# Will this change to a Trainium2 kernel pass its check?

The kernel runs 3 model parts in a row (gemma1b, dsv2, olmo1) on the 8 cores of one Trainium2 chip. It is written with Tile and Bass and kept as a source tree under src/, which a build step joins into one file. The check builds it, runs it in the instruction-level simulator with the race detector on, and compares the outputs with a reference. The source before the change passes.

## The change

~~~diff
--- a/src/dsv2/out.py
+++ b/src/dsv2/out.py
@@ -31,7 +31,7 @@
         t = mm(k, k.banks.acc(bank, 128, 1), sb["x2_sq"][:, m, _cols(g)], sb["ones"][:, 0:1], m == 0, m == 1, mark=m == 1)
     k.dve.wait(t)
     a = k.banks.free[bank] = copy(k.dve, sb["xg_src"].bitcast(F32)[:, g, 128:129], k.banks.acc(bank, 128, 1))
-    before = [k.m["y0b", 2], k.m["y0_rows", 2].read] if g else []
+    before = [k.m["y0b", 2]] if g else []
     k.m["xg", g] = k.exchange.gather(sb[f"xg{g}"].bitcast(I32)[:], sb["xg_src"].bitcast(I32)[:, g, :], "R p c -> S p R c", after=[a, k.m["xg_src", g], *before])
 def token_scales(k, g, bank):
     sb = k.sb
--- a/src/schedule.py
+++ b/src/schedule.py
@@ -69,7 +69,6 @@
     attend.softmax(k, (2, 3))
     qkv.values(k, 2)
     turn_x.own_x(k, 6)
-    inputs.load_down(k, 0, 2, k.pe.last)
     attend.turn_probs(k, 0, 4)
     attend.turn_probs(k, 1, 5)
     attend.mix(k, 7)
@@ -85,9 +84,9 @@
     act_tables.use(k, "gelu")
 def stream_for_dsv2(k):
     done = [k.m["x1", 2], k.m["y_attn"]]
-    d_inputs.load_tiles(k, "w_q", 4, 10, k.m["hT", 0])
-    inputs.load_down(k, 2, 7)
-    d_inputs.load_tiles(k, "w_q", 10, 16)
+    inputs.load_down(k, 0, 3, k.m["hT", 0])
+    inputs.load_down(k, 3, 7)
+    d_inputs.load_tiles(k, "w_q", 4, 16)
     d_inputs.load_tiles(k, "w_lift", 0, 4)
     d_inputs.load_tiles(k, "w_o", 0, 16)
     d_inputs.pad(k, done)
@@ -105,11 +104,12 @@
             fold.fold_tile(k, "wkv", i)
     for j in range(7):
         up(1, j)
-        if j > 1:
-            fold.fold_tile(k, "wq", 2 * j - 4), fold.fold_tile(k, "wq", min(2 * j - 3, 8))
-    gemma1b_down(k, 0, (4, 5, 6))
-    act_tables.use(k, "exp")
-    gemma1b_down(k, 1, (7, 4, 5))
+    act_tables.use(k, "exp")
+    for n, bank in enumerate((4, 5, 6, 7, 4, 5)):
+        mlp.down_part(k, n // 3, n % 3, bank, n % 3 == 1)
+        for i in {0: (0, 1), 1: (2, 3), 3: (4, 5), 4: (6, 7)}.get(n, ()):
+            fold.fold_tile(k, "wq", i)
+    fold.fold_tile(k, "wq", 8)
     fold.fold_lift(k)
     late(0), late(1), late(2)
     finish.start(k, 0, 7)
@@ -156,7 +156,6 @@
     project.latents(k, 1, 4)
     project.rotate_keys(k, 1, 3)
     queries(k, 1, (5, 6, 7))
-    finish.rows(k, 1, (0, 1))
     lift_half(k, 0, (4, 5, 2, 3))
     d_attend.scores(k, 0, 0, 6)
     d_attend.scores(k, 0, 1, 7)
@@ -178,7 +177,6 @@
     d_attend.turn_probs(k, 1, 1, 3)
     d_attend.mix(k, 1, 0, 6)
     d_attend.mix(k, 1, 1, 7)
-    finish.rows(k, 2, (0, 1))
     turn_keys(k, (2, 3), 1, 2, 3)
     d_out.w_o(k, 0, 4)
     d_out.residual(k, 0, 4)
@@ -190,15 +188,14 @@
     d_out.residual(k, 1, 5)
     turn_keys(k, (6, 7), 5)
     d_out.send(k, 1, 1)
-    turn_keys(k, (6, 7), 6, 7)
+    finish.rows(k, 1, (2, 3))
     o_project.prepare(k)
     d_mlp.zero_rows(k)
 def stream_for_olmo1(k):
     for i in range(3):
         for k0 in (0, 8):
             o_inputs.load_projection(k, i, k0, k0 + 8, ())
-    for part in (2, 3, 4):
-        o_inputs.load_values(k, part, k.m["keys read", part] if part < 4 else k.m["y0_rows", 2].read)
+    o_inputs.load_values(k, 2, k.m["keys read", 2])
 def dsv2_mlp_and_olmo1(k):
     up = lambda g, j: d_mlp.up_tile(k, g, j, UP[j % 2])
     def down(g, *quads, banks=(0, 1, 2, 3)):
@@ -211,13 +208,16 @@
     d_mlp.act(k, 0)
     up(1, 0)
     down(0, 0, 1, 2, 3, banks=(4, 5, 6, 7))
+    turn_keys(k, (4, 5), 6, 7)
+    o_inputs.load_values(k, 3, k.m["keys read", 3])
+    up(1, 1)
     turn_keys(k, (4, 5), 8, 9)
-    up(1, 1)
-    turn_keys(k, (4, 5), 10, 11)
     up(1, 2)
     d_mlp.finish(k, 0, 6)
     o_project.send(k)
+    finish.rows(k, 2, (4, 5))
     up(1, 3)
+    turn_keys(k, (6, 7), 10, 11)
     for part in (0, 1):
         o_inputs.load_values(k, part, k.m["keys read", part + 4])
     o_inputs.load_wo(k, k.m["y1b", 0])
@@ -233,6 +233,7 @@
         o_project.project(k, i, 5)
     o_project.token_scales(k, 4)
     down(1, 2, 3)
+    o_inputs.load_values(k, 4, k.m["y0_rows", 2].read)
     o_inputs.load_values(k, 5, k.m["d_y", 1].read)
     o_project.rotate(k, 4, 5)
     up(2, 1)
~~~

## Review

The diff reorders src/schedule.py: load_down moves, finish.rows for groups 1 and 2 move later with new banks, turn_keys calls shift, and out.py drops a wait on the read of y0_rows 2. Which calls stand around each hunk in the first half of src/schedule.py, and which of them come between the old and new places?

~~~text
$ cat -n src/schedule.py | sed -n '60,139p'
60	    qkv.turn_rotated(k, "k", 2, 0)
61	    qkv.rotate(k, "q", 1, 0)
62	    qkv.turn_rotated(k, "q", 0, 1)
63	    qkv.values(k, 1)
64	    qkv.project(k, "v", 2)
65	    inputs.load_up(k, "w_up", 6, 9, k.pe.last)
66	    attend.scores(k, 0, 2)
67	    qkv.turn_rotated(k, "q", 1, 0)
68	    attend.scores(k, 1, 3)
69	    attend.softmax(k, (2, 3))
70	    qkv.values(k, 2)
71	    turn_x.own_x(k, 6)
72	    inputs.load_down(k, 0, 2, k.pe.last)
73	    attend.turn_probs(k, 0, 4)
74	    attend.turn_probs(k, 1, 5)
75	    attend.mix(k, 7)
76	def gemma1b_out(k):
77	    consts.turn_gains(k, 6)
78	    fold.turn_tables(k, 7)
79	    warm(k, 8, 5)
80	    d_inputs.load_kv(k, [k.m["mix"], k.m["kr", "q", 1], k.m["xo"]])
81	    d_inputs.load_tiles(k, "w_q", 0, 4)
82	    out.w_o(k, 0)
83	    for g in range(3):
84	        out.residual(k, g, (1, 6, 7)[g], 0)
85	    act_tables.use(k, "gelu")
86	def stream_for_dsv2(k):
87	    done = [k.m["x1", 2], k.m["y_attn"]]
88	    d_inputs.load_tiles(k, "w_q", 4, 10, k.m["hT", 0])
89	    inputs.load_down(k, 2, 7)
90	    d_inputs.load_tiles(k, "w_q", 10, 16)
91	    d_inputs.load_tiles(k, "w_lift", 0, 4)
92	    d_inputs.load_tiles(k, "w_o", 0, 16)
93	    d_inputs.pad(k, done)
94	    d_inputs.load_up(k, "gate", 0, 4, done)
95	UP = ((0, 2), (1, 3))
96	def gemma1b_down(k, g, banks=(0, 1, 2)):
97	    for c in range(3):
98	        mlp.down_part(k, g, c, banks[c], c == 1)
99	def gemma1b_mlp(k):
100	    up = lambda g, j: mlp.up_tile(k, g, j, UP[j % 2])
101	    late = lambda j: mlp.late_tile(k, 2, j, UP[j % 2])
102	    for j in range(7):
103	        up(0, j)
104	        for i in {1: (0, 1), 2: (2, 3), 3: (4, 5), 4: (6, 7), 5: (8,)}.get(j, ()):
105	            fold.fold_tile(k, "wkv", i)
106	    for j in range(7):
107	        up(1, j)
108	        if j > 1:
109	            fold.fold_tile(k, "wq", 2 * j - 4), fold.fold_tile(k, "wq", min(2 * j - 3, 8))
110	    gemma1b_down(k, 0, (4, 5, 6))
111	    act_tables.use(k, "exp")
112	    gemma1b_down(k, 1, (7, 4, 5))
113	    fold.fold_lift(k)
114	    late(0), late(1), late(2)
115	    finish.start(k, 0, 7)
116	    late(3)
117	    finish.end(k, 0, 4)
118	    late(4)
119	    finish.send(k, 0, 5)
120	    finish.start(k, 1, 6)
121	    late(5)
122	    finish.end(k, 1, 7)
123	    late(6)
124	    finish.send(k, 1, 4)
125	    act_tables.use(k, "gelu")
126	    mlp.late_act(k, 2)
127	    act_tables.use(k, "exp")
128	def queries(k, g, banks):
129	    for part, bank in zip((2, 0, 1), banks):
130	        project.query_tile(k, g, part, bank)
131	    project.rotate_queries(k, g, banks[0])
132	def lift_half(k, g, banks):
133	    a, b, c, d = banks
134	    lift.latent_squares(k, g)
135	    lift.keys(k, g, 0, a)
136	    lift.keys(k, g, 1, b)
137	    lift.latent_scales(k, g, c)
138	    lift.values(k, g, d)
139	    lift.scale_keys(k, g, 0, a)
~~~

These lines show the old load_down at lines 72 and 89, and the old fold order at lines 106-112, but nothing of finish.rows yet. From the hunks at 156 to 233: what stands around finish.rows, turn_keys and load_values in the later half, and in which order do banks and calls follow?

~~~text
$ cat -n src/schedule.py | sed -n '140,219p'
140	    lift.scale_keys(k, g, 1, b)
141	def turn_keys(k, banks, *halves):
142	    for n in halves:
143	        o_keys.turn_half(k, n // 2, n % 2, banks[n % 2], n % 2 == 1)
144	def stream_for_mlp(k):
145	    for name, first in (("gate", 4), ("up", 0)):
146	        for k0 in range(first, 16, 4):
147	            d_inputs.load_up(k, name, k0, k0 + 4, k.m["yr", 0])
148	    d_inputs.load_down(k, k.m["folded"])
149	    k.m["kT free"] = k.m["up done", 2]
150	def dsv2_attention(k):
151	    project.latents(k, 0, 4)
152	    project.rotate_keys(k, 0, 3)
153	    queries(k, 0, (5, 6, 7))
154	    gemma1b_down(k, 2)
155	    finish.rows(k, 0, (3, 4))
156	    project.latents(k, 1, 4)
157	    project.rotate_keys(k, 1, 3)
158	    queries(k, 1, (5, 6, 7))
159	    finish.rows(k, 1, (0, 1))
160	    lift_half(k, 0, (4, 5, 2, 3))
161	    d_attend.scores(k, 0, 0, 6)
162	    d_attend.scores(k, 0, 1, 7)
163	    d_attend.softmax(k, 0, (6, 7))
164	    lift_half(k, 1, (4, 5, 0, 1))
165	    for chunk, free in ((0, k.m["query", 1, 1]), (1, k.m["query", 1, 1]), (2, [k.m["kn", 1, 1], k.m["d_v", 1]])):
166	        o_inputs.load_keys(k, chunk, free)
167	    d_attend.turn_probs(k, 0, 0, 2)
168	    d_attend.turn_probs(k, 0, 1, 3)
169	    d_attend.mix(k, 0, 0, 6)
170	    d_attend.mix(k, 0, 1, 7)
171	    d_attend.scores(k, 1, 0, 4)
172	    d_attend.scores(k, 1, 1, 5)
173	    d_attend.softmax(k, 1, (4, 5))
174	    turn_keys(k, (0, 1), 0)
175	    finish.start(k, 2, 0)
176	    finish.end(k, 2, 1)
177	    d_attend.turn_probs(k, 1, 0, 2)
178	    d_attend.turn_probs(k, 1, 1, 3)
179	    d_attend.mix(k, 1, 0, 6)
180	    d_attend.mix(k, 1, 1, 7)
181	    finish.rows(k, 2, (0, 1))
182	    turn_keys(k, (2, 3), 1, 2, 3)
183	    d_out.w_o(k, 0, 4)
184	    d_out.residual(k, 0, 4)
185	    turn_keys(k, (6, 7), 4)
186	    d_out.send(k, 0, 0)
187	    d_out.w_o(k, 1, 5)
188	    for chunk in (3, 4, 5):
189	        o_inputs.load_keys(k, chunk, k.m["d_out", 1] if chunk == 3 else k.m["keys read", chunk - 4])
190	    d_out.residual(k, 1, 5)
191	    turn_keys(k, (6, 7), 5)
192	    d_out.send(k, 1, 1)
193	    turn_keys(k, (6, 7), 6, 7)
194	    o_project.prepare(k)
195	    d_mlp.zero_rows(k)
196	def stream_for_olmo1(k):
197	    for i in range(3):
198	        for k0 in (0, 8):
199	            o_inputs.load_projection(k, i, k0, k0 + 8, ())
200	    for part in (2, 3, 4):
201	        o_inputs.load_values(k, part, k.m["keys read", part] if part < 4 else k.m["y0_rows", 2].read)
202	def dsv2_mlp_and_olmo1(k):
203	    up = lambda g, j: d_mlp.up_tile(k, g, j, UP[j % 2])
204	    def down(g, *quads, banks=(0, 1, 2, 3)):
205	        for n in quads:
206	            d_mlp.down(k, g, n // 2, n % 2, banks[n], n % 2 == 1)
207	    d_out.token_scales(k, 0, 5)
208	    act_tables.use(k, "silu")
209	    for j in range(6):
210	        up(0, j)
211	    d_mlp.act(k, 0)
212	    up(1, 0)
213	    down(0, 0, 1, 2, 3, banks=(4, 5, 6, 7))
214	    turn_keys(k, (4, 5), 8, 9)
215	    up(1, 1)
216	    turn_keys(k, (4, 5), 10, 11)
217	    up(1, 2)
218	    d_mlp.finish(k, 0, 6)
219	    o_project.send(k)
~~~

These lines place finish.rows for group 1 at line 159 and group 2 at line 181, and o_inputs.load_values at line 201 with waits on keys read and the read of y0_rows 2. What does finish.rows in src/gemma1b/finish.py, the module the diff calls, write, read and publish, and on which engine and queue does it run?

~~~text
$ cat -n src/gemma1b/finish.py | sed -n '1,60p'
1	from src.common.kit import ALU, F32, I32
2	from src.common.norms import squares, token_scale
3	from src.common.ops import act_copy, tt, turn
4	from src.gemma1b.config import EACH, KT
5	from src.gemma1b.mlp import total
6	from src.gemma1b.out import norm_end, norm_start, own
7	def start(k, g, bank):
8	    y, ready = total(k, g, bank)
9	    k.banks.free[bank] = norm_start(k, g, y, ready, k.g["g_m2"])
10	def y0_of(k, g):
11	    return k.sb[f"yr_src{g}"][:, 0:9, :]
12	def end(k, g, bank):
13	    sb, y = k.sb, y0_of(k, g)
14	    a = norm_end(k, g, bank)
15	    k.dve.wait(a)
16	    k.m["y0b", g] = k.m["norm free", g % 2] = tt(k.dve, y, sb[f"yg{g % 2}"][:], sb["x1"][:, :, own(g)], ALU.add)
17	    if g < 2:
18	        k.m["y0 sq", g] = squares(k, y, k.m["y0b", g], sb[f"nsq{g % 2}"][:])
19	def send(k, g, bank):
20	    sb, src = k.sb, k.sb[f"yr_src{g}"]
21	    ones = [sb["twos"][:] if kt < 7 else sb["ones"][:] for kt in range(KT)]
22	    ready = [k.m["y0 sq", g], k.m["twos"]]
23	    scale = src.bitcast(F32)[:].rearrange("p a b -> p (a b)")[:, 72:88]
24	    a = k.m["norm free", g % 2] = token_scale(k, sb[f"nsq{g % 2}"][:], ready, scale, 2048, bank, ones)
25	    k.m["yr", g] = k.exchange.gather(sb[f"yr{g}"].bitcast(I32)[:].rearrange("p r a b -> p r (a b)"), src.bitcast(I32)[:].rearrange("p a b -> p (a b)"),
26	                                      "R p f -> S p R f", after=[a, k.m["y0b", g]])
27	def rows(k, g, banks):
28	    sb, done, before = k.sb, [], k.m.get("y0 read")
29	    k.pe.wait(k.m["y0b", g])
30	    for b, k0, k1 in ((banks[0], 0, 5), (banks[1], 5, 9)):
31	        k.pe.wait(k.banks.free[b])
32	        for kt in range(k0, k1):
33	            t = turn(k, k.banks.turn(b, EACH, 128, 128 * (kt - k0)), y0_of(k, g)[:, kt, :], k.c["ident"], mark=kt == k1 - 1)
34	        k.act.wait(t, before)
35	        e = k.banks.free[b] = act_copy(k, sb["y0_tok"][:, 128 * k0 : 128 * k1], k.banks.turn(b, EACH, 128 * (k1 - k0)))
36	        done.append(e)
37	    k.m["y0_rows", g] = k.exchange.gather(k.out_rows[g][:, :, :], sb["y0_tok"][:], "R p f -> S R p f", after=done)
38	    k.m["y0 read"] = k.m["y0_rows", g].read
~~~

Lines 27-38 show PE turning yr_src tiles after y0b, ACT copying into y0_tok after y0 read, and a gather from y0_tok whose mark becomes y0_rows and whose read becomes y0 read; so yr_src1 and yr_src2 are read later than before and y0_tok lives longer. Where in src/ are yr_src, y0_tok, xg, y0_rows, y0b and y0 read set, placed or used?

~~~text
$ grep -rnE 'yr_src|y0_tok|y0_rows|"y0b"|"y0 read"|"xg|xg\{|xg_src|"keys read"|"folded"' src
src/olmo1/keys.py:8:    k.m["keys read", chunk] = t
src/main.py:22:    k.out_rows = [nc.dram_tensor(f"y0_rows{g}", [8, 16, 1152], BF, addr_space="Shared") for g in range(3)]
src/gemma1b/plan.py:21:        at = row("D", at, (f"h_src{g}", [128, KT, EACH], BF), (f"yr_src{g}", [128, KT + 2, EACH], BF))
src/gemma1b/plan.py:22:    at = row("D", at, ("y0_tok", [16, 1152], BF))
src/gemma1b/finish.py:11:    return k.sb[f"yr_src{g}"][:, 0:9, :]
src/gemma1b/finish.py:16:    k.m["y0b", g] = k.m["norm free", g % 2] = tt(k.dve, y, sb[f"yg{g % 2}"][:], sb["x1"][:, :, own(g)], ALU.add)
src/gemma1b/finish.py:18:        k.m["y0 sq", g] = squares(k, y, k.m["y0b", g], sb[f"nsq{g % 2}"][:])
src/gemma1b/finish.py:20:    sb, src = k.sb, k.sb[f"yr_src{g}"]
src/gemma1b/finish.py:26:                                      "R p f -> S p R f", after=[a, k.m["y0b", g]])
src/gemma1b/finish.py:28:    sb, done, before = k.sb, [], k.m.get("y0 read")
src/gemma1b/finish.py:29:    k.pe.wait(k.m["y0b", g])
src/gemma1b/finish.py:35:        e = k.banks.free[b] = act_copy(k, sb["y0_tok"][:, 128 * k0 : 128 * k1], k.banks.turn(b, EACH, 128 * (k1 - k0)))
src/gemma1b/finish.py:37:    k.m["y0_rows", g] = k.exchange.gather(k.out_rows[g][:, :, :], sb["y0_tok"][:], "R p f -> S R p f", after=done)
src/gemma1b/finish.py:38:    k.m["y0 read"] = k.m["y0_rows", g].read
src/schedule.py:148:    d_inputs.load_down(k, k.m["folded"])
src/schedule.py:189:        o_inputs.load_keys(k, chunk, k.m["d_out", 1] if chunk == 3 else k.m["keys read", chunk - 4])
src/schedule.py:201:        o_inputs.load_values(k, part, k.m["keys read", part] if part < 4 else k.m["y0_rows", 2].read)
src/schedule.py:222:        o_inputs.load_values(k, part, k.m["keys read", part + 4])
src/schedule.py:256:    for name, arrival in (("y0_rows0", k.m["y0_rows", 0]), ("y0_rows1", k.m["y0_rows", 1]), ("y0_rows2", k.m["y0_rows", 2]), ("y1_all0", k.m["y1_rows", 0])):
src/dsv2/mlp.py:6:    k.pe.wait(k.m["d_pad"], k.m[w], k.m["xg", h], k.banks.free[bank])
src/dsv2/mlp.py:8:        t = mm(k, k.banks.acc(bank, 128, n), k.sb[w][:, FF * kt + h0 : FF * kt + h0 + 128], k.sb[f"xg{h}"][:, kt // 2, 128 * (kt % 2) + c0 : 128 * (kt % 2) + c0 + n],
src/dsv2/plan.py:21:    row("D", 17408, ("xg1", [128, 8, 258], BF), ("d_prob1", [128, 2, 256], F32))
src/dsv2/plan.py:22:    row("D", 27136, ("xg0", [128, 8, 258], BF), ("xg_src", [128, 2, 258], BF))
src/dsv2/fold.py:13:    dve.wait(k.m.get(f"d_{what}_raw"), k.m.get(("loaded", f"d_{what}_raw")), k.m["gains"], k.m.get("folded"))
src/dsv2/fold.py:22:    k.m["folded"] = k.m[f"d_{what}"] = a
src/dsv2/fold.py:42:    k.m["folded"] = t
src/dsv2/attend.py:32:        k.m["d_mix", g] = k.exchange.gather(sb[f"d_mix{g}"][:], sb["d_mix_src"][:], "R p h t -> S p R h t", after=[e, k.m["y0b", 2] if g else None])
src/dsv2/out.py:24:    e = tt(dve, sb["xg_src"][:, g, 0:256].rearrange("p (m t) -> p m t", m=2), sb["x2"][:, :, _cols(g)], over_tokens(k.g["d_m"], 128), ALU.mult)
src/dsv2/out.py:25:    k.m["xg_src", g] = e
src/dsv2/out.py:33:    a = k.banks.free[bank] = copy(k.dve, sb["xg_src"].bitcast(F32)[:, g, 128:129], k.banks.acc(bank, 128, 1))
src/dsv2/out.py:34:    before = [k.m["y0b", 2], k.m["y0_rows", 2].read] if g else []
src/dsv2/out.py:35:    k.m["xg", g] = k.exchange.gather(sb[f"xg{g}"].bitcast(I32)[:], sb["xg_src"].bitcast(I32)[:, g, :], "R p c -> S p R c", after=[a, k.m["xg_src", g], *before])
src/dsv2/out.py:39:    k.dve.wait(k.m["xg", g])
src/dsv2/out.py:40:    parts = sb[f"xg{g}"].bitcast(F32)[:, :, 128:129].rearrange("p r c -> p c r")
~~~

The grep points to src/gemma1b/plan.py lines 21-22 for yr_src and y0_tok in row D, and src/dsv2/plan.py lines 21-22 for xg1 at 17408 and xg_src. At which offsets do yr_src1, yr_src2 and y0_tok lie, where does w_down sit, and which other tiles could fall on those bytes?

~~~text
$ cat -n src/gemma1b/plan.py | sed -n '1,60p'
1	from src.common.kit import BF, F32
2	from src.gemma1b.config import EACH, FF, GROUPS, KT, OWN, PAD
3	BLOCK = 8704
4	def place(k):
5	    row = k.sb.row
6	    row("A", 0, ("x_tok", [128, 3, 1152], BF), ("xT", [128, 9, 384], BF), ("w_k", [128, 9, 256], BF), ("w_v", [128, 9, 256], BF),
7	        ("w_q", [128, 9, 256], BF), ("w_o", [128, 8, 1152], BF))
8	    row("B", 0, ("w_gate", [128, KT * FF + PAD], BF), ("w_up", [128, KT * FF + PAD], BF), ("w_down", [128, 7, 1152], BF))
9	    row("C", 22656, ("junk", [128, 3, 1152], BF), ("x48", [48, 1152], BF))
10	    at = row("D", 0, ("mask", [128, 2, 384], BF), ("cos", [128, 3, 128], BF), ("sin", [128, 3, 128], BF), ("head_gains", [1, 512], BF),
11	             ("ck", [128, 3, 256], F32), ("sk", [128, 3, 256], F32), ("cq", [128, 2, 256], F32), ("sq", [128, 2, 256], F32),
12	             ("kT", [128, 2, 384], BF), ("qT", [128, 2, 192], BF), ("v", [128, 3, 256], BF), ("t1", [128, 2, 256], F32),
13	             ("t2", [128, 2, 256], F32), ("kr", [128, 2, 256], BF), ("prob", [128, 2, 384], F32), ("probn", [128, 2, 384], BF),
14	             ("probT", [128, 3, 192], BF))
15	    at = row("D", at, ("mix_src", [128, 8, 2, 24], BF), ("mix", [128, 8, 2, 24], BF), ("cos_q", [128, 2, 128], BF), ("sin_q", [128, 2, 128], BF))
16	    assert at <= 32768
17	    at = row("D", 32768, ("xo", [128, KT, OWN], BF), ("x1", [128, KT, OWN], F32))
18	    for slot in (0, 1):
19	        at = row("D", at, (f"nsq{slot}", [128, KT, EACH], BF), (f"yg{slot}", [128, KT, EACH], F32), (f"x1g{slot}", [128, KT, EACH], F32))
20	    for g in range(GROUPS):
21	        at = row("D", at, (f"h_src{g}", [128, KT, EACH], BF), (f"yr_src{g}", [128, KT + 2, EACH], BF))
22	    at = row("D", at, ("y0_tok", [16, 1152], BF))
23	    assert at <= 43712
24	    for g in range(GROUPS):
25	        row("D", BLOCK * g, (f"hT{g}", [128, 8, KT, EACH], BF), (f"hid{g}", [128, 7, 128], BF), (f"y_src{g}", [128, 8, KT, EACH], BF),
26	            (f"y_dst{g}", [128, 8, KT, EACH], BF))
27	    row("D", BLOCK * 2 + 2304 + 1792, ("gate2", [128, 7, 128], BF))
28	    row("D", BLOCK * GROUPS, ("act1", [128, 2, 128], BF))
~~~

Lines 17-22 place xo and x1 in row D from 32768 on, then nsq, yg and x1g, then h_src and yr_src, then y0_tok; lines 25-26 put group 2 at twice 8704, which is 17408, the start of xg1. Line 8 puts w_down in row B after w_gate and w_up. Which tiles does src/dsv2/plan.py, which the grep named for xg1, place on those row D and row B bytes?

~~~text
$ cat -n src/dsv2/plan.py | sed -n '1,50p'
1	from src.common.kit import BF, F32
2	from src.dsv2.config import FF, GROUPS, PAD
3	def place(k):
4	    row = k.sb.row
5	    row("C", 0, ("d_wq", [128, 9, 384], BF), ("d_wkv", [128, 9, 192], BF), ("d_lift", [128, 4, 512], BF), ("d_wo", [128, 16, 256], BF),
6	        ("d_down", [128, 6, 2048], BF))
7	    row("C", 27264, ("d_wq_raw", [128, 16, 384], BF), ("d_wkv_raw", [128, 16, 192], BF))
8	    row("A", 0, ("d_gate", [128, 16 * FF + PAD], BF), ("d_up", [128, 16 * FF + PAD], BF))
9	    at = row("D", 43712, *((f"yr{h}", [128, 8, 11, 16], BF) for h in (0, 1)),
10	             *((f"kvT{h}", [128, 512], BF) for h in (0, 1)), *((f"kv_src{h}", [128, 64], BF) for h in (0, 1)),
11	             *((f"k_raw{h}", [128, 128], BF) for h in (0, 1)))
12	    at = row("D", at, ("qn", [128, 2, 256], BF), ("q_raw", [128, 256], BF), ("q_rot", [128, 256], BF), ("d_t1", [128, 128], F32),
13	        ("d_t2", [128, 128], F32), ("d_cosT", [128, 256], BF), ("d_sinT", [128, 256], BF), ("d_mix_src", [128, 2, 128], BF),
14	        ("k_rot", [128, 256], BF), ("kn", [128, 2, 256], BF), ("fold", [128, 384], F32))
15	    assert k.sb.at["fold"] == 58304 and at <= 60096
16	    row("D", 60096, ("x2", [128, 2, 256], F32))
17	    row("D", 0, ("lat_sq0", [128, 4, 128], BF), ("lat_r0", [128, 128], F32), ("d_prob0", [128, 2, 128], F32), ("d_probn0", [128, 2, 128], BF),
18	        ("d_probT0", [128, 2, 128], BF), ("d_v", [128, 2, 256], BF), ("d_mix0", [128, 8, 2, 128], BF))
19	    row("D", 8704, ("lat_sq1", [128, 4, 128], BF), ("lat_r1", [128, 128], F32), ("d_probn1", [128, 2, 256], BF), ("d_probT1", [128, 2, 256], BF))
20	    row("D", 13312, ("d_mix1", [128, 8, 2, 128], BF))
21	    row("D", 17408, ("xg1", [128, 8, 258], BF), ("d_prob1", [128, 2, 256], F32))
22	    row("D", 27136, ("xg0", [128, 8, 258], BF), ("xg_src", [128, 2, 258], BF))
23	    row("D", 12288, ("x2_sq", [128, 2, 256], BF))
24	    row("D", 0, ("r2", [128, 256], F32), ("d_a", [128, 6, 128], BF))
25	    row("D", 3584, ("y1_tok", [128, 2, 256], BF), *((f"d_hid{g}", [128, 6, n], BF) for g, (_, n) in enumerate(GROUPS)), ("y1b", [128, 2, 256], BF))
26	    row("D", 8704, *((f"d_y_src{g}", [128, 8, 2, n], BF) for g, (_, n) in enumerate(GROUPS)))
27	    for g, place_ in enumerate((58560, 43712, 32768)):
28	        row("D", place_, (f"d_y_dst{g}", [128, 8, 2, GROUPS[g][1]], BF))
29	    row("B", 24576, ("y1_all0", [128, 8, 256], BF), ("y1_all1", [128, 8, 256], BF))
~~~

Lines 9-28 put d_y_dst2 at 32768, xg1 and d_prob1 from 17408 on, xg0 and xg_src from 27136 on; the last two do not reach y0_tok. No row B w_down neighbour appeared here beside y1_all at line 29. Which lines of src/olmo1 place row tiles in D and B, keys and values above all?

~~~text
$ grep -rnE 'row\(|at = |GROUPS.*=|^(EACH|OWN|KT|FF|PAD) ?=|EACH,|def load_|def turn_half|def (gather|dma|own|alloc|take|load)\(|k\.(sp|pool|act|pe|dve)\.(dma|load)|banks.free\[' src/olmo1
src/olmo1/inputs.py:3:def load_keys(k, chunk, after):
src/olmo1/inputs.py:6:def load_projection(k, i, k0, k1, after):
src/olmo1/inputs.py:9:def load_values(k, part, after):
src/olmo1/inputs.py:13:def load_wo(k, after):
src/olmo1/project.py:18:    k.m["o_c"] = k.banks.free[bank] = tt(k.dve, sb["o_c"][:], y, over_tiles(mean, 16), ALU.subtract)
src/olmo1/project.py:24:    k.pe.wait(k.m["o_cg"], k.m["o_w", i], k.banks.free[bank] if i == 0 else None)
src/olmo1/project.py:33:    k.m["o_scale"] = k.banks.free[bank] = rsqrt(k, scale[:], scale[:], var, 1.0, sb["eps"][:])
src/olmo1/project.py:39:    k.m["o_vT"] = k.banks.free[qkv_bank] = tt(dve, sb["o_vT"][:].rearrange("p (h b) -> p h b", h=2), qkv[:, 4:6, :], over_tiles(sb["o_scale"][:], 2), ALU.mult)
src/olmo1/project.py:40:    k.pe.wait(a, k.m["o_rot"], k.banks.free[bank])
src/olmo1/project.py:46:    k.m["o_qxk"] = k.banks.free[bank] = tt(dve, sb["o_qxk"][:], sb["o_q"][:], rot[:, 96:192], ALU.mult)
src/olmo1/plan.py:4:    row("B", 0, ("o_kT", [128, 96, 128], BF), ("o_w", [128, 16, 768], BF))
src/olmo1/plan.py:5:    row("B", 24576 + 8192, ("y2_all", [48, 8, 256], BF))
src/olmo1/plan.py:6:    row("C", 0, ("o_keys", [128, 4, 16, 128], BF))
src/olmo1/plan.py:7:    at = row("C", 0, ("o_v0", [128, 64, 128], BF), ("y1T", [128, 8, 2, 48], BF), ("o_c", [128, 16, 48], BF), ("o_sq", [128, 16, 48], BF),
src/olmo1/plan.py:10:    row("D", 36864, ("o_v1", [128, 16, 128], BF))
src/olmo1/plan.py:11:    at = row("D", 46272, ("o_v2", [128, 16, 128], BF), ("o_wo", [128, 16, 256], BF))
src/olmo1/plan.py:13:    at = row("D", 40960, ("o_e", [96, 128], F32), ("o_p", [96, 128], BF), ("o_pT", [128, 96], BF), ("o_qk", [128, 4, 48], BF),
src/olmo1/plan.py:16:    row("D", 25600, ("o_cg", [128, 16, 48], BF))
src/olmo1/plan.py:17:    row("D", 31232, ("o_s", [128, 96], F32))
src/olmo1/attend.py:5:    k.pe.wait(k.m["o_q"], k.m["o_kT"], k.banks.free[bank] if first == 0 else None)
src/olmo1/attend.py:11:    a = k.banks.free[s_bank] = copy(k.dve, sb["o_s"][:], k.banks.acc(s_bank, 128, PAIRS))
src/olmo1/attend.py:12:    k.pe.wait(k.m["o_qxk"], k.m["ones_f"], k.banks.free[new_bank])
src/olmo1/attend.py:14:    k.pe.wait(a, k.m["ident_f"], k.banks.free[bank])
src/olmo1/attend.py:29:    k.banks.free[bank] = k.banks.free[new_bank] = a
src/olmo1/attend.py:39:    k.pe.wait(k.m["o_p"], k.banks.free[bank])
src/olmo1/attend.py:42:    k.m["o_pT"] = k.banks.free[bank] = copy(k.dve, sb["o_pT"][:], k.banks.turn(bank, 128, PAIRS))
src/olmo1/attend.py:43:    k.pe.wait(k.m["o_w_new"], k.banks.free[new_bank])
src/olmo1/attend.py:47:    k.m["o_new v"] = k.banks.free[new_bank] = tt(k.dve, sb["o_qxk"][:], sb["o_vT"][:], w, ALU.mult)
src/olmo1/attend.py:50:    k.pe.wait(k.m["o_pT"], k.m["o_v"], k.banks.free[bank] if first == 0 else None)
src/olmo1/attend.py:56:        a = k.banks.free[bank] = tt(k.dve, sb["o_q"][:], out, sb["o_qxk"][:], ALU.add)
src/olmo1/out.py:5:    k.pe.wait(k.m["o_mix"], k.m["o_wo"], k.banks.free[bank])
src/olmo1/out.py:11:    k.m["y2b"] = k.banks.free[bank] = tt(k.dve, y2[:], out, sb["y1b"][:, :, 0:48], ALU.add)
src/olmo1/out.py:14:    k.pe.wait(k.m["y2b"], k.banks.free[bank])
src/olmo1/out.py:18:    a = k.banks.free[bank] = copy(k.dve, tok[:], k.banks.turn(bank, 48, 256))
src/olmo1/keys.py:3:def turn_half(k, chunk, part, bank, on_act):
src/olmo1/keys.py:5:    k.pe.wait(k.m["keys", chunk], k.banks.free[bank])
src/olmo1/keys.py:13:    e = k.banks.free[bank] = act_copy(k, out, src) if on_act else copy(k.dve, out, src)
~~~

The grep points to src/olmo1/plan.py: o_v1 at 36864 of row D and a run of tiles from 40960 beginning with o_e, o_p, o_pT and o_qk, both near y0_tok; o_kT, o_w and o_keys lie in rows B and C. Which tiles stand from 40960 on?

~~~text
$ cat -n src/olmo1/plan.py | sed -n '1,20p'
1	from src.common.kit import BF, F32
2	def place(k):
3	    row = k.sb.row
4	    row("B", 0, ("o_kT", [128, 96, 128], BF), ("o_w", [128, 16, 768], BF))
5	    row("B", 24576 + 8192, ("y2_all", [48, 8, 256], BF))
6	    row("C", 0, ("o_keys", [128, 4, 16, 128], BF))
7	    at = row("C", 0, ("o_v0", [128, 64, 128], BF), ("y1T", [128, 8, 2, 48], BF), ("o_c", [128, 16, 48], BF), ("o_sq", [128, 16, 48], BF),
8	             ("o_mix", [128, 8, 2, 48], BF))
9	    assert at <= 22656
10	    row("D", 36864, ("o_v1", [128, 16, 128], BF))
11	    at = row("D", 46272, ("o_v2", [128, 16, 128], BF), ("o_wo", [128, 16, 256], BF))
12	    assert at == 58560
13	    at = row("D", 40960, ("o_e", [96, 128], F32), ("o_p", [96, 128], BF), ("o_pT", [128, 96], BF), ("o_qk", [128, 4, 48], BF),
14	             ("o_vT", [128, 96], F32), ("o_q", [128, 96], BF), ("o_qxk", [128, 96], F32))
15	    assert at <= 43712
16	    row("D", 25600, ("o_cg", [128, 16, 48], BF))
17	    row("D", 31232, ("o_s", [128, 96], F32))
~~~

Lines 13-14 run from 40960: o_e 512, o_p 256, o_pT 192, o_qk 384, so o_qk spans 41920 to 42304 and o_vT 42304 to 42688, near y0_tok. In src/olmo1/project.py, which the grep listed as writing o_vT at line 39, which engines write o_qk and o_vT, and behind which waits?

~~~text
$ cat -n src/olmo1/project.py | sed -n '1,56p'
1	from src.common.kit import ALU, BF, F32
2	from src.common.norms import column_sums, over_tiles, over_tokens, squares
3	from src.common.ops import copy, mm, rsqrt, stt, ts, tt
4	def prepare(k):
5	    sb, dve = k.sb, k.dve
6	    temp = sb.tiny("o_rot_t", [128, 128], F32)
7	    dve.wait(k.m["consts"], k.m["gains"])
8	    a = ts(dve, temp[:], k.c["ident"], k.g["cos"], ALU.mult)
9	    dve.wait(a)
10	    k.m["o_rot"] = stt(dve, sb.tiny("o_rot", [128, 128], BF)[:], k.c["swap128"], k.g["sin"], temp[:], ALU.mult, ALU.add)
11	    k.m["ones_f"] = k.pool.done(k.nc.gpsimd.memset(sb.tiny("ones_f", [128, 1], F32)[:], 1.0))
12	def send(k):
13	    k.m["y1T"] = k.exchange.gather(k.sb["y1T"][:], k.sb["y1b"][:, :, 0:48], "R p m t -> S p R m t", after=[k.m["y1b", 0]])
14	def center(k, bank):
15	    sb, y = k.sb, k.sb["y1T"][:].rearrange("p r m t -> p (r m) t")
16	    mean, t = column_sums(k, bank, [y[:, j, :] for j in range(16)], sb["over2048"][:], [k.m["y1T"], k.m["over2048"]])
17	    k.dve.wait(k.m["y1T"], t)
18	    k.m["o_c"] = k.banks.free[bank] = tt(k.dve, sb["o_c"][:], y, over_tiles(mean, 16), ALU.subtract)
19	    k.dve.wait(k.m["o_c"])
20	    k.m["o_cg"] = tt(k.dve, sb["o_cg"][:], sb["o_c"][:], over_tokens(k.g["o_a"], 48), ALU.mult)
21	    k.m["o_sq"] = squares(k, sb["o_c"][:], k.m["o_c"], sb["o_sq"][:])
22	def project(k, i, bank):
23	    out = k.banks.acc(bank, 128, 288).rearrange("p (t b) -> p t b", t=6)
24	    k.pe.wait(k.m["o_cg"], k.m["o_w", i], k.banks.free[bank] if i == 0 else None)
25	    for part in (2 * i, 2 * i + 1):
26	        for j in range(16):
27	            k.m["o_qkv"] = mm(k, out[:, part, :], k.sb["o_w"][:, j, 128 * part : 128 * part + 128], k.sb["o_cg"][:, j, :], j == 0, j == 15, mark=j == 15)
28	def token_scales(k, bank):
29	    sb = k.sb
30	    scale = sb.tiny("o_scale", [128, 48], F32)
31	    var, t = column_sums(k, bank, [sb["o_sq"][:, j, :] for j in range(16)], sb["over2048"][:], [k.m["o_sq"]])
32	    k.act.wait(t)
33	    k.m["o_scale"] = k.banks.free[bank] = rsqrt(k, scale[:], scale[:], var, 1.0, sb["eps"][:])
34	def rotate(k, bank, qkv_bank):
35	    sb, dve = k.sb, k.dve
36	    qkv = k.banks.acc(qkv_bank, 128, 288).rearrange("p (t b) -> p t b", t=6)
37	    dve.wait(k.m["o_qkv"], k.m["o_scale"])
38	    a = tt(dve, sb["o_qk"][:], qkv[:, 0:4, :], over_tiles(sb["o_scale"][:], 4), ALU.mult)
39	    k.m["o_vT"] = k.banks.free[qkv_bank] = tt(dve, sb["o_vT"][:].rearrange("p (h b) -> p h b", h=2), qkv[:, 4:6, :], over_tiles(sb["o_scale"][:], 2), ALU.mult)
40	    k.pe.wait(a, k.m["o_rot"], k.banks.free[bank])
41	    rot = k.banks.acc(bank, 128, 192)
42	    t = mm(k, rot, sb["o_rot"][:], sb["o_qk"][:].rearrange("p a b -> p (a b)"), True, True, mark=True)
43	    dve.wait(t)
44	    k.m["o_q"] = copy(dve, sb["o_q"][:], rot[:, 0:96])
45	    dve.wait(k.m["o_q"])
46	    k.m["o_qxk"] = k.banks.free[bank] = tt(dve, sb["o_qxk"][:], sb["o_q"][:], rot[:, 96:192], ALU.mult)
~~~

DVE writes o_qk at line 38 and o_vT at line 39 after a wait at line 37 that names o_qkv and o_scale; neither names y0_rows, so the y0_tok gather read is a candidate loser. From the diff's last hunk, near line 233: which calls come before o_project.rotate, and does one of them wait on y0_rows 2, its read or a later gather?

~~~text
$ cat -n src/schedule.py | sed -n '207,266p'
207	    d_out.token_scales(k, 0, 5)
208	    act_tables.use(k, "silu")
209	    for j in range(6):
210	        up(0, j)
211	    d_mlp.act(k, 0)
212	    up(1, 0)
213	    down(0, 0, 1, 2, 3, banks=(4, 5, 6, 7))
214	    turn_keys(k, (4, 5), 8, 9)
215	    up(1, 1)
216	    turn_keys(k, (4, 5), 10, 11)
217	    up(1, 2)
218	    d_mlp.finish(k, 0, 6)
219	    o_project.send(k)
220	    up(1, 3)
221	    for part in (0, 1):
222	        o_inputs.load_values(k, part, k.m["keys read", part + 4])
223	    o_inputs.load_wo(k, k.m["y1b", 0])
224	    up(1, 4)
225	    up(1, 5)
226	    d_mlp.act(k, 1)
227	    act_tables.use(k, "exp")
228	    o_project.center(k, 4)
229	    d_out.token_scales(k, 1, 5)
230	    up(2, 0)
231	    down(1, 0, 1)
232	    for i in range(3):
233	        o_project.project(k, i, 5)
234	    o_project.token_scales(k, 4)
235	    down(1, 2, 3)
236	    o_inputs.load_values(k, 5, k.m["d_y", 1].read)
237	    o_project.rotate(k, 4, 5)
238	    up(2, 1)
239	    o_attend.scores(k, 0, 96, 4)
240	    up(2, 2)
241	    o_attend.turn_scores(k, 4, 5, 6)
242	    up(2, 3)
243	    o_attend.softmax(k, 5, 6)
244	    d_mlp.finish(k, 1, 7)
245	    rows.rows(k, 0, 7)
246	    up(2, 4)
247	    o_attend.turn_probs(k, 5, 6)
248	    o_attend.mix(k, 0, 96, 4)
249	    up(2, 5)
250	    act_tables.use(k, "silu")
251	    d_mlp.act(k, 2)
252	    o_out.w_o(k, 4)
253	    down(2, 0)
254	    o_out.rows(k, 5)
255	    down(2, 1, 2, 3)
256	    for name, arrival in (("y0_rows0", k.m["y0_rows", 0]), ("y0_rows1", k.m["y0_rows", 1]), ("y0_rows2", k.m["y0_rows", 2]), ("y1_all0", k.m["y1_rows", 0])):
257	        k.finished.output(k.sp, name, arrival)
258	    d_mlp.finish(k, 2, 6)
259	    rows.rows(k, 1, 5)
260	def run(k):
261	    gemma1b_attention(k)
262	    gemma1b_out(k)
263	    stream_for_dsv2(k)
264	    gemma1b_mlp(k)
265	    stream_for_mlp(k)
266	    dsv2_attention(k)
~~~

Lines 220-237 name no wait on y0_rows 2 or its read before o_project.rotate; the diff puts load_values 4, which names that read, ahead of load_values 5 and rotate, and the outputs come at line 256. What do gather of k.exchange and its read property use as engine, queue and semaphore?

~~~text
$ grep -rnE 'def gather|class |\.read\b|def wait|wait_ge|then_inc|def (row|place|free|done|load)\(|dma_start|remote|sem_clear|barrier' src/common
src/common/finished.py:1:class Finished:
src/common/finished.py:9:        lane.eng.nop().then_inc(sem, 1)
src/common/finished.py:12:            lane.eng.nop().then_inc(self.sem, 1)
src/common/finished.py:13:    def done(self):
src/common/kit.py:14:class Kit:
src/common/arena.py:5:class Arena:
src/common/arena.py:27:    def row(self, zone, at, *items):
src/common/banks.py:2:class Banks:
src/common/stream.py:4:class Stream:
src/common/stream.py:8:    def load(self, out, in_, after=()):
src/common/stream.py:15:        sp.eng.dma_start(out=out, in_=in_).then_inc(self.ring[slot], 16)
src/common/lanes.py:1:class Mark:
src/common/lanes.py:4:class Lane:
src/common/lanes.py:9:    def done(self, inst):
src/common/lanes.py:10:        inst.then_inc(self.sem, 1)
src/common/lanes.py:14:    def wait(self, *marks):
src/common/lanes.py:20:            self.eng.wait_ge(sem, value)
src/common/consts.py:24:class Batch:
src/common/consts.py:27:    def load(self, out, in_):
src/common/consts.py:28:        self.lane.eng.dma_start(out=out, in_=in_).then_inc(self.sem, 16)
src/common/exchange.py:4:class Exchange:
src/common/exchange.py:13:        trigger = pool.eng.remote_dma_broadcast_einops(out, in_, remote_sem=arrived, local_sem=read, **word)
src/common/exchange.py:14:        mark = Mark(arrived, trigger.ins.remote_sem_inc())
src/common/exchange.py:15:        mark.read = Mark(read, pool.eng.remote_dma_broadcast_local_sem_inc)
src/common/exchange.py:17:        self.all_read.append(mark.read)
src/common/exchange.py:25:    def gather(self, out, in_, word, after=()):
~~~

The grep points to src/common/exchange.py lines 13-25: a gather is triggered on pool as a remote broadcast with separate arrived and read semaphores. Does gather itself wait for an earlier or its own read on pool, which could order o_project.rotate after the y0_tok read without a named wait?

~~~text
$ cat -n src/common/exchange.py | sed -n '1,40p'
1	from concourse import mybir
2	from src.common.lanes import Mark
3	F32 = mybir.dt.float32
4	class Exchange:
5	    def __init__(self, k):
6	        self.k, self.sends = k, 0
7	        self.all_read = []
8	    def _send(self, after, out, in_, **word):
9	        pool = self.k.pool
10	        pool.wait(after)
11	        n, self.sends = self.sends, self.sends + 1
12	        arrived, read = self.k.tc.alloc_semaphore(f"arrived{n}"), self.k.tc.alloc_semaphore(f"read{n}")
13	        trigger = pool.eng.remote_dma_broadcast_einops(out, in_, remote_sem=arrived, local_sem=read, **word)
14	        mark = Mark(arrived, trigger.ins.remote_sem_inc())
15	        mark.read = Mark(read, pool.eng.remote_dma_broadcast_local_sem_inc)
16	        mark.ready = after
17	        self.all_read.append(mark.read)
18	        return mark
19	    def prime(self):
20	        sb = self.k.sb
21	        if "prime_src" not in sb.tensors:
22	            self.k.m["prime_src"] = self.k.pool.done(self.k.nc.gpsimd.memset(sb.tiny("prime_src", [128, 2], F32)[:], 0.0))
23	        landing = sb.tiny(f"prime{self.sends}", [128, 8, 2], F32)
24	        self.all_read.append(self.gather(landing[:], sb["prime_src"][:], "R p c -> S p R c", after=[self.k.m["prime_src"]]))
25	    def gather(self, out, in_, word, after=()):
26	        return self._send(after, out, in_, repeat=word)
27	    def scatter(self, out, in_, word, after=()):
28	        return self._send(after, out, in_, rearrange=word)
~~~

Gather does not wait for an earlier or its own read: src/common/exchange.py lines 8-18 wait for the after marks, then trigger a broadcast with a new read semaphore. So y0_tok, at 40160 to 42464 by plan.py lines 17-22, meets o_qk at 41920 to 42304 with no wait found. Does the check on the changed kernel report that pair, or some other fault?

## Verdict

1. The change moves finish.rows for group 2 behind o_project.send, and drops its read from the xg1 gather (src/dsv2/out.py:34); load_values 4 still takes it.
2. Row D: 32768 + xo 864 + x1 1728 + two slots of 1440 + three groups of 640 = 40160, the start of y0_tok (2304 bytes, to 42464; gemma1b/plan.py:17-22). o_v1 (36864 to 40960) overlaps it, and load_values 4 likely fills it behind the read.
3. o_qk follows o_e 512, o_p 256, o_pT 192 from 40960: 41920 to 42304. o_vT starts at 42304 (olmo1/plan.py:13-14). Both overlap y0_tok.
4. Before: the xg1 gather waited for the read, and DVE waits for xg1 (out.py:39) in token_scales 1 before rotate, so DVE came after it.
5. Now: rotate (olmo1/project.py:37-39) waits for o_qkv and o_scale. Beside the load_values 4 that the diff adds, schedule.py:220-237 and project.py name no wait on y0_rows 2. The gather is only triggered on pool, with its own read semaphore (exchange.py:8-18). DVE can write while the DMA reads: this risk weighs most and likely fires.
6. Closed: values 0, 1 and 3 still follow the keys read marks of chunks 4, 5 and 3. xg1 lies at 17408 to 21536, away from y0_tok.
7. Open: the w_down and w_q load order, the down_part and fold interleaving, and xg1 against group 2 tiles on other cores; each likely holds.

Forecast: data race.

## The check

~~~text
tile_stack_gemma1b_dsv2_olmo1.py: 42 modules, 1576 lines
E   concourse.bass_interp.WorkerRaceCondition: Worker process crashed during simulation: 1 (exit code 1), 2 (exit code 1), 3 (exit code 1), 4 (exit code 1), 5 (exit code 1), 6 (exit code 1), 7 (exit code 1), 8 (exit code 1)
E   Worker 1 raised bass_rust.RaceCondition: Single-core race (core 0)
E   WRITE(timed_kernel/o_qk_231) without proper synchronization with prior op READ(timed_kernel/y0_tok_140) that updates read20 to 16, but this WRITE only waited on read20 >= 0. The prior op reads the source of core 0's remote-DMA group 20: 1 of 8 directions arrived; core 0 semaphore 168: arrival value 28, this WRITE is ordered after 0 (semaphore values counted in increments since the start of the program).
E   Prior Instruction I-3095 :  PL RemoteDMABroadcastHostgenTriggerAnt wait:S[lane_act]>=124 out=[dt.bfloat16@y0_rows2_set:[[1, 1], [1, 147456]]] in=[dt.bfloat16@timed_kernel/y0_tok_140_set:[[1152, 16], [1, 1152]]] contiguous_bytes=2304 remote_sem=168 remote_sem_name=arrived20 local_sem_update=SyncUpdate(sync_type='semaphore', id=169, ant_name='read20', update_mode='sem-add-imm', update_value=16, update_reg=None) src_stride_d=0 src_stride_i=262144 src_stride_j=0 dst_stride_s=36864 dst_stride_i=2304 dst_stride_j=0 dim_i=16 dim_j=1 dst_shared=True cce=0 cce_dtype=0 replica_group_size=8 port_peer_only=False  layer=timed_kernel
E   Current Instruction I-3560 : DVE TensorTensor wait:S[lane_act]>=133 out=[dt.bfloat16@timed_kernel/o_qk_231_set:[[192, 128], [1, 192]]] in=[dt.float32@bank5_set:[[512, 128], [1, 192]], dt.float32@timed_kernel/o_scale_3476_set:[[48, 128], [0, 4], [1, 48]]] op=AluOpType.mult  update:S[lane_dve]++1 layer=timed_kernel
E   Prior READ AP: PhysicalAccessPattern(ap=[[1152, 16], [1, 1152]], offset=0, dtype=dt.bfloat16, dynamic_ap_info=None, memref='timed_kernel/y0_tok_140', memsetref='timed_kernel/y0_tok_140_set', shape_register=None, bass_ap=None)
E   Current WRITE AP: PhysicalAccessPattern(ap=[[192, 128], [1, 192]], offset=0, dtype=dt.bfloat16, dynamic_ap_info=None, memref='timed_kernel/o_qk_231', memsetref='timed_kernel/o_qk_231_set', shape_register=None, bass_ap=None)
E   Shadow view of prior READ:1139
E   Shadow view of current WRITE:2098
E   Prior Instruction Traceback:
E     File "test_sim_stack_gemma1b_dsv2_olmo1.py", line 1161, in test_tile_stack_gemma1b_dsv2_olmo1
E       _rtest()
E     File "test_sim_stack_gemma1b_dsv2_olmo1.py", line 867, in test_tile_stack_gemma1b_dsv2_olmo1
E       _ret = tile_stack_gemma1b_dsv2_olmo1_kernel(tc, ins, outs)
E     File "src/main.py:25, in tile_stack_gemma1b_dsv2_olmo1_kernel
E       schedule__run(k)
E     File "src/schedule.py:269, in schedule__run
E       schedule__dsv2_mlp_and_olmo1(k)
E     File "src/schedule.py:218, in schedule__dsv2_mlp_and_olmo1
E       gemma1b_finish__rows(k, 2, (4, 5))
E     File "src/gemma1b/finish.py:37, in gemma1b_finish__rows
E       k.m["y0_rows", g] = k.exchange.gather(k.out_rows[g][:, :, :], sb["y0_tok"][:], "R p f -> S R p f", after=done)
E     File "src/common/exchange.py:26, in gather
E       return self._send(after, out, in_, repeat=word)
E     File "src/common/exchange.py:13, in _send
E       trigger = pool.eng.remote_dma_broadcast_einops(out, in_, remote_sem=arrived, local_sem=read, **word)
E     File "concourse/bass.py", line 830, in remote_dma_broadcast_einops
E   Current Instruction Traceback:
E     File "test_sim_stack_gemma1b_dsv2_olmo1.py", line 1161, in test_tile_stack_gemma1b_dsv2_olmo1
E       _rtest()
E     File "test_sim_stack_gemma1b_dsv2_olmo1.py", line 867, in test_tile_stack_gemma1b_dsv2_olmo1
E       _ret = tile_stack_gemma1b_dsv2_olmo1_kernel(tc, ins, outs)
E     File "src/main.py:25, in tile_stack_gemma1b_dsv2_olmo1_kernel
E       schedule__run(k)
E     File "src/schedule.py:269, in schedule__run
E       schedule__dsv2_mlp_and_olmo1(k)
E     File "src/schedule.py:238, in schedule__dsv2_mlp_and_olmo1
E       olmo1_project__rotate(k, 4, 5)
E     File "src/olmo1/project.py:38, in olmo1_project__rotate
...
E     File "src/common/ops.py:14, in common_ops__tt
E       return lane.done(lane.eng.tensor_tensor(out=out, in0=a, in1=b, op=op))
E   caused by RuntimeError: in instruction I-3560: OpDebugInfo(OpDebugInfoData { op_name: None, tensorizer_id: None, filename: Some("tile_stack_gemma1b_dsv2_olmo1.py"), lineno: Some(292), bass_funcname: Some("common_ops__tt"), kernel_name: Some("test_tile_stack_gemma1b_dsv2_olmo1:timed_kernel"), 
E   (The other workers' errors are in this exception's `raised`, and on stderr.)
1 failed
~~~

## Finding the cause

The check reported a data race: DVE writes o_qk at project.py:38 without waiting for read20, the y0_tok gather of finish.py:37. In check.log, do the remaining workers report the same pair, or also another pair of tiles or lines?

~~~text
$ grep -rnE 'raised |without proper synchronization|caused by RuntimeError' check.log
574:E   Worker 1 raised bass_rust.RaceCondition: Single-core race (core 0)
575:E   WRITE(timed_kernel/o_qk_231) without proper synchronization with prior op READ(timed_kernel/y0_tok_140) that updates read20 to 16, but this WRITE only waited on read20 >= 0. The prior op reads the source of core 0's remote-DMA group 20: 1 of 8 directions arrived; core 0 semaphore 168: arrival value 28, this WRI
622:E   caused by RuntimeError: in instruction I-3560: OpDebugInfo(OpDebugInfoData { op_name: None, tensorizer_id: None, filename: Some("tile_stack_gemma1b_dsv2_olmo1.py"), lineno: Some(292), bass_funcname: Some("common_ops__tt"), kernel_name: Some("test_tile_stack_gemma1b_dsv2_olmo1:
~~~

The src/olmo1 listing gave load_values at line 9 of src/olmo1/inputs.py, and the diff now issues parts in the order 2, 3, 0, 1, 4, 5. How does load_values pick its tile for a part, which queue does it use, and does o_v cover each part in that order?

~~~text
$ cat -n src/olmo1/inputs.py | sed -n '1,20p'
1	from src.common.stream import tiles
2	from src.olmo1.config import CHUNK, PLACES
3	def load_keys(k, chunk, after):
4	    h, b = divmod(CHUNK * chunk, 48)
5	    k.m["keys", chunk] = k.stream.load(k.sb["o_keys"][:, chunk % PLACES], k.ins["olmo1_k_past"][b : b + CHUNK, h, :, :].rearrange("b s e -> s b e"), after)
6	def load_projection(k, i, k0, k1, after):
7	    out, name = k.sb["o_w"][:, k0:k1, 256 * i : 256 * i + 256], "qkv"[i]
8	    k.m.setdefault(("o_w", i), []).append(k.stream.load(out, tiles(k.ins[f"olmo1_w_{name}"], k0, k1), after))
9	def load_values(k, part, after):
10	    h, b = divmod(CHUNK * part, 48)
11	    out = k.sb["o_v0"][:, CHUNK * part : CHUNK * part + CHUNK, :] if part < 4 else k.sb[f"o_v{part - 3}"][:]
12	    k.m.setdefault("o_v", []).append(k.stream.load(out, k.ins["olmo1_v_past"][b : b + CHUNK, h, :, :].rearrange("b s e -> s b e"), after))
13	def load_wo(k, after):
14	    k.m["o_wo"] = k.stream.load(k.sb["o_wo"][:], tiles(k.ins["olmo1_w_o"], 0, 16), after)
~~~

The grep over src/common gave Stream.load at src/common/stream.py line 8, which issues dma_start on sp and increments a ring semaphore. How does a ring slot order successive loads, and do the moved load_down and load_values calls keep the waits of earlier loads on sp?

~~~text
$ cat -n src/common/stream.py | sed -n '1,30p'
1	from src.common.lanes import Mark
2	def tiles(dram, k0, k1, p=128):
3	    return dram[p * k0 : p * k1, :].rearrange("(k p) c -> p k c", p=p)
4	class Stream:
5	    def __init__(self, k, depth=16):
6	        self.k, self.depth, self.count = k, depth, 0
7	        self.ring = [k.tc.alloc_semaphore(f"stream{i}") for i in range(depth)]
8	    def load(self, out, in_, after=()):
9	        sp = self.k.sp
10	        sp.wait(after)
11	        turn, slot = divmod(self.count, self.depth)
12	        self.count += 1
13	        if turn:
14	            sp.wait(Mark(self.ring[slot], 16 * turn))
15	        sp.eng.dma_start(out=out, in_=in_).then_inc(self.ring[slot], 16)
16	        return Mark(self.ring[slot], 16 * (turn + 1))
~~~

The log shows the o_qk and y0_tok pair for worker 1 and no error text of the others; load_values appends each part's mark to o_v and Stream.load orders ring slots, so the new part order likely holds. The diff also moved act_tables.use exp ahead of the group 0 down_part calls. Does down_part or up_tile in src/gemma1b/mlp.py, the module named in that hunk, need gelu later?

~~~text
$ cat -n src/gemma1b/mlp.py | sed -n '1,60p'
1	from src.common.kit import ACT, ALU
2	from src.common.ops import act_copy, activate, copy, mm, tt
3	from src.gemma1b.config import EACH, FF, HIDDEN, KT
4	def up_tile(k, g, j, banks):
5	    sb, pe, (h0, size), slot = k.sb, k.pe, HIDDEN[j], j % 2
6	    for w, bank in zip(("w_gate", "w_up"), banks):
7	        pe.wait(k.m["hT", g], k.m[w], k.m["pad"], k.banks.free[bank])
8	        for kt in range(KT):
9	            t = mm(k, k.banks.acc(bank, 128, 128), sb[w][:, FF * kt + h0 : FF * kt + h0 + 128], sb[f"hT{g}"][:, :, kt, :],
10	                   kt == 0, kt == KT - 1, mark=kt == KT - 1)
11	        if w == "w_gate":
12	            k.act.wait(t, k.m.get(("act1 free", slot)))
13	            a = k.banks.free[bank] = activate(k, sb["act1"][0:size, slot, :], k.banks.acc(bank, size, 128), ACT.Gelu_apprx_tanh)
14	    k.dve.wait(a, t)
15	    e = tt(k.dve, sb[f"hid{g}"][0:size, j, :], sb["act1"][0:size, slot, :], k.banks.acc(banks[1], size, 128), ALU.mult)
16	    k.banks.free[banks[1]] = k.m["act1 free", slot] = k.m["hid", g, j] = e
17	def late_tile(k, g, j, banks):
18	    sb, (h0, size) = k.sb, HIDDEN[j]
19	    for w, bank, out in (("w_gate", banks[0], sb["gate2"]), ("w_up", banks[1], sb[f"hid{g}"])):
20	        k.pe.wait(k.m["hT", g], k.banks.free[bank])
21	        for kt in range(KT):
22	            t = mm(k, k.banks.acc(bank, 128, 128), sb[w][:, FF * kt + h0 : FF * kt + h0 + 128], sb[f"hT{g}"][:, :, kt, :],
23	                   kt == 0, kt == KT - 1, mark=kt == KT - 1)
24	        k.dve.wait(t)
25	        k.m["late", g] = k.banks.free[bank] = copy(k.dve, out[0:size, j, :], k.banks.acc(bank, size, 128))
26	    k.m["up done", g] = t
27	def late_act(k, g):
28	    sb, size = k.sb, HIDDEN[-1][1]
29	    parts = ((slice(0, 128), slice(0, 6)), (slice(0, size), slice(6, 7)))
30	    k.act.wait(k.m["late", g])
31	    for rows, tiles in parts:
32	        a = activate(k, sb["gate2"][rows, tiles, :], sb["gate2"][rows, tiles, :], ACT.Gelu_apprx_tanh)
33	    k.dve.wait(a)
34	    for rows, tiles in parts:
35	        hid = sb[f"hid{g}"][rows, tiles, :]
36	        e = tt(k.dve, hid, sb["gate2"][rows, tiles, :], hid, ALU.mult)
37	    for j in range(len(HIDDEN)):
38	        k.m["hid", g, j] = e
39	def down_part(k, g, c, bank, on_act):
40	    sb, pe = k.sb, k.pe
41	    y = k.banks.acc(bank, 128, 384).rearrange("p (m s t) -> p m s t", m=3, s=8)
42	    pe.wait(k.m["w_down"], k.banks.free[bank])
43	    for m in range(3 * c, 3 * c + 3):
44	        for j, (_, size) in enumerate(HIDDEN):
45	            pe.wait(k.m["hid", g, j])
46	            t = mm(k, k.banks.acc(bank, 128, 128, 128 * (m - 3 * c)), sb["w_down"][0:size, j, 128 * m : 128 * m + 128], sb[f"hid{g}"][0:size, j, :],
47	                   j == 0, j == 6, mark=j == 6)
48	    lane = k.act if on_act else k.dve
49	    lane.wait(t)
50	    out = sb[f"y_src{g}"][:, :, 3 * c : 3 * c + 3, :].rearrange("p s m t -> p m s t")
51	    e = k.banks.free[bank] = act_copy(k, out, y) if on_act else copy(k.dve, out, y)
52	    k.m["y part", g, c] = e
53	    if c == 2:
54	        k.m["down", g] = t
55	        k.m["y", g] = k.exchange.scatter(sb[f"y_dst{g}"][:], sb[f"y_src{g}"][:], "R p S k t -> S p R k t", after=[k.m["y part", g, i] for i in range(3)])
56	def total(k, g, bank):
57	    y = k.banks.acc(bank, 128, KT * EACH)
58	    k.pe.wait(k.m["y", g], k.banks.free[bank])
59	    for r in range(8):
60	        t = mm(k, y, k.c["ident"], k.sb[f"y_dst{g}"][:, r, :, :], r == 0, r == 7, mark=r == 7)
~~~

Lines 4-55 of src/gemma1b/mlp.py show that up_tile activates with Gelu, while down_part issues matmuls, copies and a scatter, so down_part needs no gelu after the moved exp; late_act needs it, after act_tables.use gelu at line 125 of src/schedule.py. The remaining fault is the pair in check.log. Does a wait on the read of y0_rows 2 ahead of the o_qk write let the check pass?

The check stops on a single-core race: the DVE write of o_qk (src/olmo1/project.py:38) is not ordered after the remote DMA that reads y0_tok (src/gemma1b/finish.py:37), with read20 at 0 of the needed 16. In row D, y0_tok spans 40160 to 42464 and o_qk 41920 to 42304, so the write can spoil rows still being sent. In the old code the gather of xg1 waited for that read at src/dsv2/out.py:34, and DVE waited for xg1 at out.py:39 before rotate. The change removes that wait and moves finish.rows for group 2 behind o_project.send. The wait of load_values 4 guards the o_v1 load on sp, and rotate at project.py:37 names o_qkv and o_scale.

~~~diff
--- a/src/olmo1/project.py
+++ b/src/olmo1/project.py
@@ -34,7 +34,7 @@
 def rotate(k, bank, qkv_bank):
     sb, dve = k.sb, k.dve
     qkv = k.banks.acc(qkv_bank, 128, 288).rearrange("p (t b) -> p t b", t=6)
-    dve.wait(k.m["o_qkv"], k.m["o_scale"])
+    dve.wait(k.m["o_qkv"], k.m["o_scale"], k.m["y0_rows", 2].read)
     a = tt(dve, sb["o_qk"][:], qkv[:, 0:4, :], over_tiles(sb["o_scale"][:], 4), ALU.mult)
     k.m["o_vT"] = k.banks.free[qkv_bank] = tt(dve, sb["o_vT"][:].rearrange("p (h b) -> p h b", h=2), qkv[:, 4:6, :], over_tiles(sb["o_scale"][:], 2), ALU.mult)
     k.pe.wait(a, k.m["o_rot"], k.banks.free[bank])
~~~

The check should pass: DVE then writes o_qk and o_vT after the y0_tok read has ended, and later writers of o_e, o_p and o_pT follow rotate through the marks they wait for, likely. The moved rows, loads and turns stay as the change set them.

~~~text
tile_stack_gemma1b_dsv2_olmo1.py: 42 modules, 1576 lines
Relative error of output 0 in the simulator: 4.993e-03
Relative error of output 1 in the simulator: 6.618e-03
Relative error of output 2 in the simulator: 7.546e-03
1 passed
~~~

## Why

In row D, y0_tok spans 40160 to 42464 and o_qk 41920 to 42304, so they share bytes. The old xg1 gather waited for the read mark of y0_rows 2 (src/dsv2/out.py:34), and DVE waited for xg1 at out.py:39, ahead of rotate. The change drops the first wait and moves finish.rows for group 2 behind o_project.send. The check then raised RaceCondition: the DVE write of o_qk (src/olmo1/project.py:38) had waited only on read20 >= 0, while the y0_tok read raises it to 16. Adding the read mark to the wait in rotate gave 1 passed; the dropped wait and the move were not tried apart. Where the o_qk write came after the y0_tok read mark, through xg1 or by a direct wait, the check passed; with neither, it failed.

Read before the verdict: src/schedule.py:60-139, src/schedule.py:140-219, src/gemma1b/finish.py:1-60, src/gemma1b/plan.py:1-60, src/dsv2/plan.py:1-50, src/olmo1/plan.py:1-20, src/olmo1/project.py:1-56, src/schedule.py:207-266, src/common/exchange.py:1-40.
